# Will this change to a Trainium2 kernel pass its check?

The kernel runs 3 model parts in a row (beit, qwen317, starcoder3) on the 8 cores of one Trainium2 chip. It is written with Tile and Bass and kept as a source tree under src/, which a build step joins into one file. The check builds it, runs it in the instruction-level simulator with the race detector on, and compares the outputs with a reference. The source before the change passes.

## The change

~~~diff
--- a/src/beit/attn.py
+++ b/src/beit/attn.py
@@ -1,6 +1,6 @@
 from src.beit import load
 from src.beit.config import ORDER, TILES
-from src.common import exchange, stream
+from src.common import clock, consts, exchange, stream
 from src.common.kit import ACT, FREE, MAX
 UNITS = 2 * TILES
 SEMS = ("a_s", "a_max", "a_exp", "a_rec", "a_pt", "a_pd", "a_pa", "a_av", "a_mix", "a_sent")
@@ -9,6 +9,9 @@
     return (s["a_pa"], (u + 1) // 4) if u % 4 == 3 else (s["a_pd"], u + 1 - (u + 1) // 4)
 def pe(k):
     nc, s, p, pT, v = k.nc.tensor, k.sem, k.sb("b_p"), k.sb("b_pT"), k.sb("b_v")
+    for pack in (1, 2):
+        consts.pe(k, pack)
+    clock.spin(k, 3, 6)
     nc.wait_ge(s["l_qe"], 2 * TILES)
     nc.wait_ge(s["l_ve"], TILES)
     stream.landed(k, nc, load.TOEP)
@@ -17,6 +20,8 @@
     for u in range(UNITS):
         r = u % 2
         nc.wait_ge(s["a_exp"], u + 1)
+        if u == 0:
+            nc.wait_ge(s["c_d"], consts.VECS[2])
         if u >= 2:
             nc.wait_ge(*emptied(s, u - 2))
         t = k.bank_bf(4 + r)
--- a/src/beit/fold.py
+++ b/src/beit/fold.py
@@ -10,14 +10,14 @@
         stream.landed(k, engine, load.WQKV + m)
 def scale_pool(k):
     nc, s = k.nc.gpsimd, k.sem
-    nc.wait_ge(s["c_d"], VECS)
+    nc.wait_ge(s["c_d"], VECS[0])
     ready(k, nc)
     for j in range(FT):
         if j not in ON_ACT:
             nc.tensor_scalar(k.sb("b_wf")[:, j, :], k.sb("b_wqkv")[:, j, :], column(k, "beit_g_a", j), 0.0, MUL, ADD).then_inc(s["w_pool"], 1)
 def scale_act(k):
     nc, s = k.nc.scalar, k.sem
-    nc.wait_ge(s["c_d"], VECS)
+    nc.wait_ge(s["c_d"], VECS[0])
     ready(k, nc)
     for j in ON_ACT:
         nc.activation(k.sb("b_wf")[:, j, :], k.sb("b_wqkv")[:, j, :], ACT.Copy, scale=column(k, "beit_g_a", j)).then_inc(s["w_act"], 1)
@@ -36,7 +36,7 @@
     nc.matmul(k.bank(2)[:, 0:128], k.sb("b_one")[0:1, :], k.sb("b_vrow")[0:1, :], start=True, stop=True).then_inc(s["w_b"], 1)
 def first_dve(k):
     nc, s = k.nc.vector, k.sem
-    nc.wait_ge(s["c_d"], VECS)
+    nc.wait_ge(s["c_d"], VECS[0])
     nc.tensor_copy(k.sb("b_bab")[:], column(k, "beit_b_a", 0, 8)).then_inc(s["w_d"], 1)
     nc.memset(k.sb("b_one")[0:1, :], 1.0)
 def bias_dve(k):
--- a/src/beit/ln1.py
+++ b/src/beit/ln1.py
@@ -1,6 +1,6 @@
 from src.beit import fold, load
 from src.beit.config import FT, TILES
-from src.common import stream
+from src.common import clock, consts, stream
 from src.common.counts import ROOT_LN1, STAT_LN1
 from src.common.kit import ACT, ADD, MUL, SUB
 SEMS = ("l_st", "l_hn", "l_tr", "l_ev", "l_qk", "l_v", "l_qe", "l_ve")
@@ -20,6 +20,9 @@
             nc.reciprocal(rs[:, n : n + 1], rs[:, n : n + 1]).then_inc(s["flip"], 1)
             nc.wait_ge(s["flip"], ROOT_LN1 + n + 1)
             nc.tensor_scalar(h[:, n, :], x[:, n, :], mv[:, n, 0:1], rs[:, n : n + 1], SUB, MUL).then_inc(s["l_hn"], 1)
+        if i == 0:
+            consts.vecs_dve(k, 0)
+            fold.first_dve(k)
         if i == 1:
             fold.bias_dve(k)
         if i == 2:
@@ -62,6 +65,9 @@
             t.then_inc(s["l_tr"], 1)
         if i == 0:
             fold.bias_pe(k)
+            clock.spin(k, 7, 4)
+        if i == TILES:
+            clock.spin(k, 3, 4)
         if i >= 1:
             n = i - 1
             if n == 0:
--- a/src/beit/load.py
+++ b/src/beit/load.py
@@ -27,7 +27,7 @@
     return k.ins[name][:, :].rearrange("(j p) c -> p j c", p=128)
 def small_dve(k):
     nc, s = k.nc.vector, k.sem["b_pre"]
-    nc.wait_ge(k.sem["c_d"], VECS)
+    nc.wait_ge(k.sem["c_d"], VECS[1])
     nc.tensor_copy(k.sb("b_lsmT")[:], column(k, "beit_ls_m", 0, 8)).then_inc(s, 1)
     nc.tensor_tensor(k.sb("b_bdl")[:], column(k, "beit_b_down", 0, 8), column(k, "beit_ls_m", 0, 8), MUL).then_inc(s, 1)
 
--- a/src/beit/oproj.py
+++ b/src/beit/oproj.py
@@ -29,6 +29,7 @@
             t.then_inc(s["o_p"], 1)
 def residual_pool(k):
     nc, s, xb = k.nc.gpsimd, k.sem["o_xb"], k.sb("b_xb")
+    nc.wait_ge(k.sem["l_ve"], TILES)
     for n in range(7):
         stream.landed(k, nc, load.SMALL + n)
     nc.tensor_tensor(xb[:], k.sb("b_bo")[:], k.sb("b_lsa")[:], MUL).then_inc(s, 1)
--- a/src/beit/plan.py
+++ b/src/beit/plan.py
@@ -6,7 +6,7 @@
                        ("b_wup", (128, 8, 512), BF), ("b_wdown", (128, 4, 1024), BF))
     folded, _ = stack(W1 + 35_328, ("b_wf", (128, 8, 384), BF), ("b_bvb", (128, 128), F32), ("b_vrow", (1, 128), F32), ("b_one", (1, 128), F32), ("b_bab", (128, 8), BF),
                       ("b_kb", (128, 1), F32))
-    packs, _ = stack(ACTS + 40_960, ("vec_rows0", (128, 128), BF), ("vec_rows1", (128, 128), BF))
+    packs, _ = stack(ACTS + 40_960, ("vec_rows0", (128, 128), BF), ("vec_rows1", (128, 128), BF), ("vec_rows2", (128, 128), BF))
     first, _ = stack(ACTS, ("b_x", (128, 5, 1024), BF), ("b_hT", (128, 8, 640), BF))
     attn, end = stack(ACTS + 20_480, ("b_qT", (128, 640), BF), ("b_kT", (128, 640), BF), ("b_v", (128, 5, 128), BF),
                       ("b_p", (128, 2, 640), BF), ("b_pT", (128, 2, 640), BF), ("b_mix", (128, 5, 128), BF))
--- a/src/common/consts.py
+++ b/src/common/consts.py
@@ -1,17 +1,17 @@
 from concourse import mybir
 from src.common.kit import ADD, BF, F32, FREE
 PACKS = (
-    (("beit_g_a", 8), ("beit_b_a", 8), ("beit_b_q", 1), ("beit_b_k", 1), ("beit_g_m", 8), ("beit_b_m", 8), ("beit_b_up", 4),
-     ("beit_b_down", 8), ("beit_ls_m", 8)),
+    (("beit_g_a", 8), ("beit_b_a", 8), ("beit_b_q", 1), ("beit_b_k", 1)),
+    (("beit_g_m", 8), ("beit_b_m", 8), ("beit_b_up", 4), ("beit_b_down", 8), ("beit_ls_m", 8)),
     (("qwen317_g_a", 16), ("qwen317_g_m", 16), ("starcoder3_g_m", 24), ("starcoder3_b_m", 24), ("starcoder3_b_up", 6)),
 )
 WIDTH = tuple(sum(n for _, n in pack) for pack in PACKS)
-SEMS = ("c_pool", "c_d", "c_v0", "c_v1", "c_p")
-VECS = 10
+SEMS = ("c_pool", "c_d", "c_v0", "c_v1", "c_v2", "c_p")
+VECS = (7, 11, 12)
 MASKED = -1e30
 def rows():
     return [("ident", (128, 128), BF), ("flip", (128, 128), BF), ("pick", (128, 16), BF), ("spread", (128, 240), BF), ("ident32", (128, 128), F32), ("ones", (128, 128), BF),
-            ("vecs0", (128, WIDTH[0]), F32), ("vecs1", (128, WIDTH[1]), F32),
+            *((f"vecs{p}", (128, w), F32) for p, w in enumerate(WIDTH)),
             ("mask", (128, 128), BF), ("warm", (128, 8), F32), ("ones32", (128, 1), F32), ("twos32", (128, 1), F32), ("eps6", (128, 1), F32), ("eps5", (128, 1), F32)]
 def column(k, name, j, n=1):
     for p, pack in enumerate(PACKS):
@@ -21,44 +21,41 @@
                 return k.sb(f"vecs{p}")[:, at + j : at + j + n]
             at += count
     raise KeyError(name)
-def loads_act(k):
-    for p, pack in enumerate(PACKS):
-        at = 0
-        k.nc.scalar.wait_ge(k.sem["c_pool"], p + 1)
-        for name, n in pack:
-            src = k.ins[name][:].rearrange("(j f) -> j f", f=128)
-            k.nc.scalar.dma_start(out=k.sb(f"vec_rows{p}")[at : at + n, :], in_=src).then_inc(k.sem[f"c_v{p}"], 16)
-            at += n
+def loads(k, engine, p):
+    at = 0
+    for name, n in PACKS[p]:
+        src = k.ins[name][:].rearrange("(j f) -> j f", f=128)
+        engine.dma_start(out=k.sb(f"vec_rows{p}")[at : at + n, :], in_=src).then_inc(k.sem[f"c_v{p}"], 16)
+        at += n
 def pool(k):
     nc, s = k.nc.gpsimd, k.sem["c_pool"]
-    for p in range(2):
-        nc.memset(k.sb(f"vec_rows{p}")[:], 0.0).then_inc(s, 1)
     for name in ("ident", "flip", "mask"):
         nc.memset(k.sb(name)[:], 0.0).then_inc(s, 1)
-    nc.wait_ge(s, 5)
     differ, least = mybir.AluOpType.not_equal, mybir.AluOpType.is_ge
-    for name, step, base, op, fill in (("ident", -1, 0, differ, 1.0), ("flip", 1, -127, differ, 1.0), ("mask", -1, 0, least, MASKED)):
+    for n, (name, step, base, op, fill) in enumerate((("ident", -1, 0, differ, 1.0), ("flip", 1, -127, differ, 1.0), ("mask", -1, 0, least, MASKED))):
         t = k.sb(name)[:]
+        nc.wait_ge(s, n + 1)
         nc.affine_select(out=t, in_=t, pattern=[[step, 128]], compare_op=op, fill=fill, base=base, channel_multiplier=1).then_inc(s, 1)
 def dve(k):
     nc, s = k.nc.vector, k.sem
     for name, value in (("eps6", 1e-6), ("eps5", 1e-5), ("ones", 1.0), ("ones32", 1.0), ("twos32", 2.0), ("spread", 0.0)):
         nc.memset(k.sb(name)[:], value).then_inc(s["c_d"], 1)
+def vecs_dve(k, p):
+    k.nc.vector.wait_ge(k.sem["c_p"], p + 1)
+    k.nc.vector.tensor_copy(k.sb(f"vecs{p}")[:], k.bank_bf(7 - p)[:, 0 : WIDTH[p]]).then_inc(k.sem["c_d"], 1)
 def dve_late(k):
     nc, s, ident = k.nc.vector, k.sem, k.sb("ident")
-    nc.wait_ge(s["c_pool"], 6)
+    nc.wait_ge(s["c_pool"], 4)
     nc.tensor_copy(k.sb("ident32")[:], ident[:]).then_inc(s["c_d"], 1)
     with k.nc.allow_low_precision("sums of zeros and one 1 are exact"):
         nc.tensor_reduce(k.sb("pick")[:], ident[:].rearrange("p (r q) -> p q r", q=16), axis=FREE, op=ADD).then_inc(s["c_d"], 1)
-    nc.wait_ge(s["c_d"], 8)
+    nc.wait_ge(s["c_d"], 9)
     nc.tensor_copy(k.sb("spread")[:, 112:128], k.sb("pick")[:]).then_inc(s["c_d"], 1)
-    for p in range(2):
-        nc.wait_ge(s["c_p"], p + 1)
-        nc.tensor_copy(k.sb(f"vecs{p}")[:], k.bank_bf(6 + p)[:, 0 : WIDTH[p]]).then_inc(s["c_d"], 1)
-def pe(k):
-    nc, s = k.nc.tensor, k.sem
-    nc.wait_ge(s["c_pool"], 6)
-    for p, pack in enumerate(PACKS):
-        nc.wait_ge(s[f"c_v{p}"], 16 * len(pack))
-        nc.transpose(k.bank_bf(6 + p)[:, 0:128], k.sb(f"vec_rows{p}")[:], k.sb("ident")[:]).then_inc(s["c_p"], 1)
+    vecs_dve(k, 1)
+    vecs_dve(k, 2)
+def pe(k, p):
+    nc, s, n = k.nc.tensor, k.sem, WIDTH[p]
+    nc.wait_ge(s["c_pool"], 4)
+    nc.wait_ge(s[f"c_v{p}"], 16 * len(PACKS[p]))
+    nc.transpose(k.bank_bf(7 - p)[:, 0:n], k.sb(f"vec_rows{p}")[0:n, :], k.sb("ident")[0:n, 0:n]).then_inc(s["c_p"], 1)
 
--- a/src/main.py
+++ b/src/main.py
@@ -17,7 +17,6 @@
 from src.qwen import oproj as q_oproj
 from src.qwen import plan as q_plan
 from src.qwen import qkv as q_qkv
-from src.star import load as s_load
 from src.star import mlp as s_mlp
 from src.star import norm as s_norm
 from src.star import plan as s_plan
@@ -50,9 +49,7 @@
         k.y2_all = nc.dram_tensor("y2_all", [256, 3072], BF)
         k.sem = sems.take(tc, LOCAL, REMOTE)
         with tc.tile_critical(name="layers"):
-            stream.issue(k, b_load.loads(k, pid), 0)
-            q_load.small_sp(k)
-            stream.issue(k, q_load.loads(k) + s_load.loads(k), b_load.END)
+            schedule.sp(k, pid)
             schedule.pe(k)
             schedule.act(k)
             schedule.dve(k)
--- a/src/schedule.py
+++ b/src/schedule.py
@@ -5,20 +5,21 @@
 from src.beit import mlp as b_mlp
 from src.beit import oproj as b_oproj
 from src.beit import tail as b_tail
-from src.common import clock, consts, mlp
+from src.common import clock, consts, mlp, stream
 from src.qwen import attn as q_attn
 from src.qwen import load as q_load
 from src.qwen import mlp as q_mlp
 from src.qwen import oproj as q_oproj
 from src.qwen import qkv as q_qkv
+from src.star import load as s_load
 from src.star import mlp as s_mlp
 from src.star import norm as s_norm
 Q, S = q_mlp.M, s_mlp.M
 def pe(k):
-    k.nc.tensor.wait_ge(k.sem["c_pool"], 6)
-    clock.spin(k, 3, 4)
-    consts.pe(k)
-    clock.spin(k, 3, 8)
+    k.nc.tensor.wait_ge(k.sem["c_pool"], 4)
+    clock.spin(k, 3, 6)
+    consts.pe(k, 0)
+    clock.spin(k, 3, 3)
     b_ln1.pe(k)
     b_attn.pe(k)
     b_oproj.pe(k)
@@ -75,7 +76,7 @@
             s_norm.rows_pe(k, 1)
     s_mlp.sum_pe(k, 1)
 def act(k):
-    consts.loads_act(k)
+    consts.loads(k, k.nc.scalar, 0)
     b_ln1.act(k)
     b_attn.act(k)
     b_oproj.act(k)
@@ -129,10 +130,9 @@
     mlp.down_act(k, S, 1)
 def dve(k):
     consts.dve(k)
+    b_ln1.dve(k)
     consts.dve_late(k)
     b_load.small_dve(k)
-    b_fold.first_dve(k)
-    b_ln1.dve(k)
     b_attn.dve(k)
     b_oproj.dve(k)
     for a in range(5):
@@ -214,4 +214,12 @@
     s_mlp.rows_pool(k, 0)
     mlp.down_pool(k, S, 1)
     s_mlp.rows_pool(k, 1)
+def sp(k, pid):
+    beit = b_load.loads(k, pid)
+    stream.issue(k, beit[: b_load.SMALL], 0)
+    consts.loads(k, k.nc.sync, 1)
+    stream.issue(k, beit[b_load.SMALL :], b_load.SMALL)
+    q_load.small_sp(k)
+    consts.loads(k, k.nc.sync, 2)
+    stream.issue(k, q_load.loads(k) + s_load.loads(k), b_load.END)
 
~~~

## Review

The change splits the vector packs into three, moves transposes into attention and alters c_pool, c_d and c_p counts. Which files and lines under src name these semaphores, VECS, the vec_rows tiles or the consts functions?

~~~text
$ grep -rnE 'c_pool|c_d"|c_p"|c_v|VECS|vec_rows|vecs|consts\.|column\(' src
src/qwen/oproj.py:56:    gain = rows.each_token(column(k, "qwen317_g_m", 0, FT), FT)
src/main.py:33:LOCAL = [*stream.names(), *counts.SEMS, *consts.SEMS, *b_load.SEMS, *b_fold.SEMS, *b_ln1.SEMS, *b_attn.SEMS, *b_oproj.SEMS, *b_mlp.SEMS, *b_tail.SEMS, *q_load.SEMS, *q_qkv.SEMS, *q_attn.SEMS, *q_oproj.SEMS,
src/main.py:42:        rows, end = arena.stack(CONSTS, *consts.rows())
src/schedule.py:18:    k.nc.tensor.wait_ge(k.sem["c_pool"], 6)
src/schedule.py:20:    consts.pe(k)
src/schedule.py:78:    consts.loads_act(k)
src/schedule.py:131:    consts.dve(k)
src/schedule.py:132:    consts.dve_late(k)
src/schedule.py:183:    consts.pool(k)
src/common/consts.py:9:SEMS = ("c_pool", "c_d", "c_v0", "c_v1", "c_p")
src/common/consts.py:10:VECS = 10
src/common/consts.py:14:            ("vecs0", (128, WIDTH[0]), F32), ("vecs1", (128, WIDTH[1]), F32),
src/common/consts.py:16:def column(k, name, j, n=1):
src/common/consts.py:21:                return k.sb(f"vecs{p}")[:, at + j : at + j + n]
src/common/consts.py:27:        k.nc.scalar.wait_ge(k.sem["c_pool"], p + 1)
src/common/consts.py:30:            k.nc.scalar.dma_start(out=k.sb(f"vec_rows{p}")[at : at + n, :], in_=src).then_inc(k.sem[f"c_v{p}"], 16)
src/common/consts.py:33:    nc, s = k.nc.gpsimd, k.sem["c_pool"]
src/common/consts.py:35:        nc.memset(k.sb(f"vec_rows{p}")[:], 0.0).then_inc(s, 1)
src/common/consts.py:46:        nc.memset(k.sb(name)[:], value).then_inc(s["c_d"], 1)
src/common/consts.py:49:    nc.wait_ge(s["c_pool"], 6)
src/common/consts.py:50:    nc.tensor_copy(k.sb("ident32")[:], ident[:]).then_inc(s["c_d"], 1)
src/common/consts.py:52:        nc.tensor_reduce(k.sb("pick")[:], ident[:].rearrange("p (r q) -> p q r", q=16), axis=FREE, op=ADD).then_inc(s["c_d"], 1)
src/common/consts.py:53:    nc.wait_ge(s["c_d"], 8)
src/common/consts.py:54:    nc.tensor_copy(k.sb("spread")[:, 112:128], k.sb("pick")[:]).then_inc(s["c_d"], 1)
src/common/consts.py:56:        nc.wait_ge(s["c_p"], p + 1)
src/common/consts.py:57:        nc.tensor_copy(k.sb(f"vecs{p}")[:], k.bank_bf(6 + p)[:, 0 : WIDTH[p]]).then_inc(s["c_d"], 1)
src/common/consts.py:60:    nc.wait_ge(s["c_pool"], 6)
src/common/consts.py:62:        nc.wait_ge(s[f"c_v{p}"], 16 * len(pack))
src/common/consts.py:63:        nc.transpose(k.bank_bf(6 + p)[:, 0:128], k.sb(f"vec_rows{p}")[:], k.sb("ident")[:]).then_inc(s["c_p"], 1)
src/beit/tail.py:47:        op = nc.tensor_tensor(rows.tiles(out[:, n, :]), rows.tiles(k.sb("b_y0T")[:, a, :]), rows.each_token(column(k, "qwen317_g_a", 8 * n, 8), 8), MUL)
src/beit/mlp.py:32:                          bias=column(k, "beit_b_up", m)).then_inc(s["u_g"], 1)
src/beit/plan.py:9:    packs, _ = stack(ACTS + 40_960, ("vec_rows0", (128, 128), BF), ("vec_rows1", (128, 128), BF))
src/beit/fold.py:4:from src.common.consts import VECS, column
src/beit/fold.py:13:    nc.wait_ge(s["c_d"], VECS)
src/beit/fold.py:17:            nc.tensor_scalar(k.sb("b_wf")[:, j, :], k.sb("b_wqkv")[:, j, :], column(k, "beit_g_a", j), 0.0, MUL, ADD).then_inc(s["w_pool"], 1)
src/beit/fold.py:20:    nc.wait_ge(s["c_d"], VECS)
src/beit/fold.py:23:        nc.activation(k.sb("b_wf")[:, j, :], k.sb("b_wqkv")[:, j, :], ACT.Copy, scale=column(k, "beit_g_a", j)).then_inc(s["w_act"], 1)
src/beit/fold.py:39:    nc.wait_ge(s["c_d"], VECS)
src/beit/fold.py:40:    nc.tensor_copy(k.sb("b_bab")[:], column(k, "beit_b_a", 0, 8)).then_inc(s["w_d"], 1)
src/beit/fold.py:45:    nc.tensor_scalar(k.sb("b_q8")[:], k.bank(3)[:, 0:1], column(k, "beit_b_q", 0), 0.125, ADD, MUL).then_inc(s["w_d"], 1)
(50 lines in all)
~~~

The grep showed 40 of 50 lines, among them vec_rows0 and vec_rows1 placed at ACTS + 40_960 in beit/plan.py line 9. What other tiles does beit/plan.py place beside the pack rows?

~~~text
$ cat -n src/beit/plan.py | sed -n '1,60p'
1	from src.common.arena import stack
2	from src.common.kit import BF, F32
3	from src.common.layout import ACTS, TAIL, W1
4	def plan():
5	    weights, _ = stack(W1, ("b_toep", (128, 2, 1152), BF), ("b_wqkv", (128, 8, 384), BF), ("b_wo", (128, 8, 1024), BF),
6	                       ("b_wup", (128, 8, 512), BF), ("b_wdown", (128, 4, 1024), BF))
7	    folded, _ = stack(W1 + 35_328, ("b_wf", (128, 8, 384), BF), ("b_bvb", (128, 128), F32), ("b_vrow", (1, 128), F32), ("b_one", (1, 128), F32), ("b_bab", (128, 8), BF),
8	                      ("b_kb", (128, 1), F32))
9	    packs, _ = stack(ACTS + 40_960, ("vec_rows0", (128, 128), BF), ("vec_rows1", (128, 128), BF))
10	    first, _ = stack(ACTS, ("b_x", (128, 5, 1024), BF), ("b_hT", (128, 8, 640), BF))
11	    attn, end = stack(ACTS + 20_480, ("b_qT", (128, 640), BF), ("b_kT", (128, 640), BF), ("b_v", (128, 5, 128), BF),
12	                      ("b_p", (128, 2, 640), BF), ("b_pT", (128, 2, 640), BF), ("b_mix", (128, 5, 128), BF))
13	    assert end == ACTS + 30_720
14	    ring, _ = stack(ACTS + 30_720, ("b_h", (128, 5, 1024), BF))
15	    mlp, _ = stack(ACTS, ("b_h2T_all", (128, 8, 8, 80), BF), ("b_recv", (128, 5, 1024), BF), ("b_part", (128, 5, 1024), BF),
16	                   ("b_hidT", (128, 4, 640), BF), ("b_h2", (80, 1024), BF), ("b_h2T", (128, 8, 80), BF))
17	    keep, end = stack(ACTS + 40_960, ("b_x1", (80, 1024), F32), ("b_xb", (80, 1024), F32), ("b_bo", (80, 1024), BF),
18	                      ("b_lsa", (80, 1024), BF), ("b_mixo", (80, 1024), BF), ("b_mixT", (128, 8, 80), BF), ("b_bv", (128, 128), BF),
19	                      ("b_xown", (80, 1024), BF), ("b_bn", (128, 5, 2, 6), F32), ("b_mv", (128, 5, 2), F32), ("b_rs", (128, 5), F32),
20	                      ("b_nmax", (128, 10), F32), ("b_sum", (128, 10), F32), ("b_rec", (128, 10), F32), ("b_q8", (128, 1), F32),
21	                      ("b_bdl", (128, 8), F32), ("b_lsmT", (128, 8), F32), ("b_xbT", (128, 5, 8, 16), F32), ("b_y0T", (128, 5, 128), BF),
22	                      ("b_ytmp", (128, 2, 8, 16), F32), ("b_ysq", (128, 2, 128), BF), ("b_y0", (128, 5, 128), BF))
23	    assert end <= TAIL, end - ACTS
24	    return weights + packs + folded + first + attn + ring + mlp + keep
~~~

The grep also showed schedule.py lines 18 and 20 as the order to be changed. What order does the PE program have at its start?

~~~text
$ cat -n src/schedule.py | sed -n '1,60p'
1	from src.beit import attn as b_attn
2	from src.beit import fold as b_fold
3	from src.beit import ln1 as b_ln1
4	from src.beit import load as b_load
5	from src.beit import mlp as b_mlp
6	from src.beit import oproj as b_oproj
7	from src.beit import tail as b_tail
8	from src.common import clock, consts, mlp
9	from src.qwen import attn as q_attn
10	from src.qwen import load as q_load
11	from src.qwen import mlp as q_mlp
12	from src.qwen import oproj as q_oproj
13	from src.qwen import qkv as q_qkv
14	from src.star import mlp as s_mlp
15	from src.star import norm as s_norm
16	Q, S = q_mlp.M, s_mlp.M
17	def pe(k):
18	    k.nc.tensor.wait_ge(k.sem["c_pool"], 6)
19	    clock.spin(k, 3, 4)
20	    consts.pe(k)
21	    clock.spin(k, 3, 8)
22	    b_ln1.pe(k)
23	    b_attn.pe(k)
24	    b_oproj.pe(k)
25	    b_mlp.up_pe(k)
26	    for a in range(5):
27	        b_mlp.down_pe(k, a)
28	        if a in (2, 3):
29	            b_tail.reduce_pe(k, a - 2)
30	    q_qkv.pe(k, 0, 0, 16)
31	    for a in (0, 1):
32	        b_tail.square_pe(k, a)
33	    for a in (2, 3, 4):
34	        b_tail.reduce_pe(k, a)
35	    for a in (0, 1):
36	        b_tail.rows_pe(k, a)
37	    q_qkv.pe(k, 1, 0, 8)
38	    q_attn.turn_pe(k, 0)
39	    q_qkv.pe(k, 1, 8, 12)
40	    q_attn.scores_pe(k, 0)
41	    q_qkv.pe(k, 1, 12, 16)
42	    for a in (2, 3, 4):
43	        b_tail.rows_pe(k, a)
44	    q_attn.weights_pe(k, 0)
45	    q_attn.mix_pe(k, 0)
46	    q_oproj.pe(k, 0)
47	    q_attn.turn_pe(k, 1)
48	    q_attn.scores_pe(k, 1)
49	    q_attn.weights_pe(k, 1)
50	    q_attn.mix_pe(k, 1)
51	    q_oproj.pe(k, 1)
52	    for a in (0, 1):
53	        q_oproj.sum_pe(k, a)
54	        q_oproj.square_pe(k, a)
55	    for a in (0, 1):
56	        for u in range(3 * a, 3 * a + 3):
57	            q_mlp.up_pe(k, u)
58	            if u == 4:
59	                s_norm.sum_pe(k, 0)
60	        if a:
~~~

first_dve lives in fold.py, while the diff moves its call into ln1.py. Which semaphores, banks and order does ln1.py use on each engine?

~~~text
$ cat -n src/beit/ln1.py | sed -n '1,80p'
1	from src.beit import fold, load
2	from src.beit.config import FT, TILES
3	from src.common import stream
4	from src.common.counts import ROOT_LN1, STAT_LN1
5	from src.common.kit import ACT, ADD, MUL, SUB
6	SEMS = ("l_st", "l_hn", "l_tr", "l_ev", "l_qk", "l_v", "l_qe", "l_ve")
7	def dve(k):
8	    nc, s = k.nc.vector, k.sem
9	    x, h, bn, mv, rs = k.sb("b_x"), k.sb("b_h"), k.sb("b_bn"), k.sb("b_mv"), k.sb("b_rs")
10	    for i in range(TILES + 4):
11	        if i < TILES:
12	            stream.landed(k, nc, load.X[i])
13	            for c in range(2):
14	                nc.bn_stats(out=bn[:, i, c, :], in_=x[:, i, c * 512 : (c + 1) * 512]).then_inc(s["l_st"], 1)
15	            nc.wait_ge(s["l_st"], 2 * i + 2)
16	            nc.bn_aggr(out=mv[:, i, :], in_=bn[:, i, :, :]).then_inc(s["stat"], 1)
17	        if 1 <= i <= TILES:
18	            n = i - 1
19	            nc.wait_ge(s["root"], ROOT_LN1 + n + 1)
20	            nc.reciprocal(rs[:, n : n + 1], rs[:, n : n + 1]).then_inc(s["flip"], 1)
21	            nc.wait_ge(s["flip"], ROOT_LN1 + n + 1)
22	            nc.tensor_scalar(h[:, n, :], x[:, n, :], mv[:, n, 0:1], rs[:, n : n + 1], SUB, MUL).then_inc(s["l_hn"], 1)
23	        if i == 1:
24	            fold.bias_dve(k)
25	        if i == 2:
26	            fold.value_dve(k)
27	        if i >= 4:
28	            n = i - 4
29	            nc.wait_ge(s["l_v"], n + 1)
30	            if n == 0:
31	                nc.wait_ge(s["w_d"], 5)
32	            nc.tensor_tensor(k.sb("b_v")[:, n, :], k.bank(6 + n % 2)[:, 0:128], k.sb("b_bvb")[:], ADD).then_inc(s["l_ve"], 1)
33	def act(k):
34	    nc, s, hT = k.nc.scalar, k.sem, k.sb("b_hT")
35	    for i in range(TILES + 3):
36	        if i < TILES:
37	            nc.wait_ge(s["stat"], STAT_LN1 + i + 1)
38	            nc.activation(k.sb("b_rs")[:, i : i + 1], k.sb("b_mv")[:, i, 1:2], ACT.Sqrt, bias=k.sb("eps6")[:]).then_inc(s["root"], 1)
39	        if i == 1:
40	            fold.scale_act(k)
41	        if 2 <= i <= TILES + 1:
42	            n = i - 2
43	            nc.wait_ge(s["l_tr"], n + 1)
44	            nc.activation(hT[:, :, n * 128 : (n + 1) * 128], k.bank_bf(n % 2).rearrange("p (j t) -> p j t", j=FT), ACT.Copy).then_inc(s["l_ev"], 1)
45	        if i >= 3:
46	            n = i - 3
47	            ps, at = k.bank(4 + n % 2), slice(n * 128, (n + 1) * 128)
48	            nc.wait_ge(s["l_qk"], 2 * n + 2)
49	            if n == 0:
50	                nc.wait_ge(s["w_d"], 3)
51	            nc.activation(k.sb("b_qT")[:, at], ps[:, 0:128], ACT.Identity, bias=k.sb("b_q8")[:], scale=0.125).then_inc(s["l_qe"], 1)
52	            nc.activation(k.sb("b_kT")[:, at], ps[:, 128:256], ACT.Identity, bias=k.sb("b_kb")[:]).then_inc(s["l_qe"], 1)
53	def pe(k):
54	    nc, s, h, hT, w = k.nc.tensor, k.sem, k.sb("b_h"), k.sb("b_hT"), k.sb("b_wf")
55	    for i in range(TILES + 1):
56	        if i < TILES:
57	            nc.wait_ge(s["l_hn"], i + 1)
58	            if i >= 2:
59	                nc.wait_ge(s["l_ev"], i - 1)
60	            for j in range(FT):
61	                t = nc.transpose(k.bank_bf(i % 2)[:, j * 128 : (j + 1) * 128], h[:, i, j * 128 : (j + 1) * 128], k.sb("ident")[:])
62	            t.then_inc(s["l_tr"], 1)
63	        if i == 0:
64	            fold.bias_pe(k)
65	        if i >= 1:
66	            n = i - 1
67	            if n == 0:
68	                nc.wait_ge(s["w_pool"], FT - len(fold.ON_ACT))
69	                nc.wait_ge(s["w_act"], len(fold.ON_ACT))
70	            nc.wait_ge(s["l_ev"], n + 1)
71	            if n >= 2:
72	                nc.wait_ge(s["l_qe"], 2 * (n - 1))
73	                nc.wait_ge(s["l_ve"], n - 1)
74	            at = slice(n * 128, (n + 1) * 128)
75	            for m in range(3):
76	                for j in range(FT):
77	                    wj, hj = w[:, j, m * 128 : (m + 1) * 128], hT[:, j, at]
78	                    out = k.bank(6 + n % 2)[:, 0:128] if m == 2 else k.bank(4 + n % 2)[:, m * 128 : (m + 1) * 128]
79	                    mm = nc.matmul(out, hj if m == 2 else wj, wj if m == 2 else hj, start=j == 0, stop=j == FT - 1)
80	                mm.then_inc(s["l_v" if m == 2 else "l_qk"], 1)
~~~

The plan lines place vec_rows at ACTS + 40_960, where b_x1 starts too, so vec_rows2 adds bytes 512 to 767 of b_x1. The hazards are b_x1 written before the late transposes, banks 7, 6, 5 shared with LN1 and attention, and the counts of c_d. Who writes b_x1 and after which waits?

~~~text
$ cat -n src/beit/oproj.py | sed -n '1,75p'
1	from src.beit import load
2	from src.beit.config import FT, OWN, TILES
3	from src.common import exchange, stream
4	from src.common.consts import column
5	from src.common.counts import ROOT_LN2, STAT_LN2
6	from src.common.kit import ACT, ADD, MUL, SUB
7	SEMS = ("o_p", "o_d", "o_a", "o_xb", "h_sent")
8	RESIDUAL = 13
9	REMOTE = ("h_in0", "h_in1", "h_in2", "h_in3")
10	HALF = FT // 2
11	PIECE = 2
12	def pe(k):
13	    nc, s, ident, mixo, h2 = k.nc.tensor, k.sem, k.sb("ident"), k.sb("b_mixo"), k.sb("b_h2")
14	    nc.wait_ge(s["a_in"], exchange.LANDED * TILES)
15	    turn(nc, (k.bank_bf(0), k.bank_bf(1)), mixo, ident, s["o_p"])
16	    nc.wait_ge(s["o_d"], 1)
17	    nc.wait_ge(s["o_a"], 1)
18	    for n in range(2):
19	        for j in range(FT):
20	            if n == 0 and j % HALF == 0:
21	                stream.landed(k, nc, load.WO + j // HALF)
22	            mm = nc.matmul(k.bank(2 + n)[0:OWN, :], k.sb("b_mixT")[:, j, :], k.sb("b_wo")[:, j, n * 512 : (n + 1) * 512], start=j == 0, stop=j == FT - 1)
23	        mm.then_inc(s["o_p"], 1)
24	    turn(nc, (k.bank_bf(4), k.bank_bf(5)), h2, ident, s["o_p"], ((s["o_d"], 9), (s["o_a"], 2)))
25	    nc.wait_ge(s["o_d"], 6)
26	    for j in range(FT):
27	        t = nc.transpose(k.bank(6 + j // HALF)[:, j % HALF * OWN : (j % HALF + 1) * OWN], k.sb("b_x1")[:, j * 128 : (j + 1) * 128], k.sb("ident32")[0:OWN, 0:OWN])
28	        if j % HALF == HALF - 1:
29	            t.then_inc(s["o_p"], 1)
30	def residual_pool(k):
31	    nc, s, xb = k.nc.gpsimd, k.sem["o_xb"], k.sb("b_xb")
32	    for n in range(7):
33	        stream.landed(k, nc, load.SMALL + n)
34	    nc.tensor_tensor(xb[:], k.sb("b_bo")[:], k.sb("b_lsa")[:], MUL).then_inc(s, 1)
35	    nc.wait_ge(s, 1)
36	    nc.tensor_tensor(xb[:], xb[:], k.sb("b_xown")[:], ADD).then_inc(s, 1)
37	def turn(nc, banks, src, ident, done, ready=None):
38	    for j in range(FT):
39	        if ready and j % HALF == 0:
40	            nc.wait_ge(*ready[j // HALF])
41	        t = nc.transpose(banks[j // HALF][:, j % HALF * OWN : (j % HALF + 1) * OWN], src[:, j * 128 : (j + 1) * 128], ident[0:OWN, 0:OWN])
42	        if j % HALF == HALF - 1:
43	            t.then_inc(done, 1)
44	def dve(k):
45	    nc, s, x1, xb = k.nc.vector, k.sem, k.sb("b_x1"), k.sb("b_xb")
46	    bn, mv, rs = k.sb("b_bn")[0:OWN], k.sb("b_mv")[0:OWN], k.sb("b_rs")[0:OWN]
47	    nc.wait_ge(s["o_p"], 1)
48	    nc.tensor_copy(k.sb("b_mixT")[:, 0:HALF, :], k.bank_bf(0)[:, 0 : HALF * OWN].rearrange("p (j t) -> p j t", t=OWN)).then_inc(s["o_d"], 1)
49	    nc.wait_ge(s["o_xb"], 2)
50	    for n in range(2):
51	        at = slice(n * 512, (n + 1) * 512)
52	        nc.wait_ge(s["o_p"], 3 + n)
53	        nc.tensor_tensor(x1[:, at], k.bank(2 + n)[0:OWN, :], k.sb("b_lsa")[:, at], MUL).then_inc(s["o_d"], 1)
54	        nc.wait_ge(s["o_d"], 3 * n + 2)
55	        nc.tensor_tensor(x1[:, at], x1[:, at], xb[:, at], ADD).then_inc(s["o_d"], 1)
56	        nc.wait_ge(s["o_d"], 3 * n + 3)
57	        nc.bn_stats(out=bn[:, 0, n, :], in_=x1[:, at]).then_inc(s["o_d"], 1)
58	    nc.wait_ge(s["o_d"], 7)
59	    nc.bn_aggr(out=mv[:, 0, :], in_=bn[:, 0, :, :]).then_inc(s["stat"], 1)
60	    nc.wait_ge(s["root"], ROOT_LN2 + 1)
61	    nc.reciprocal(rs[:, 0:1], rs[:, 0:1]).then_inc(s["flip"], 1)
62	    nc.wait_ge(s["flip"], ROOT_LN2 + 1)
63	    nc.scalar_tensor_tensor(rs[:, 1:2], mv[:, 0, 0:1], -1.0, rs[:, 0:1], MUL, MUL).then_inc(s["o_d"], 1)
64	    nc.tensor_scalar(k.sb("b_h2")[:, 0:512], x1[:, 0:512], mv[:, 0, 0:1], rs[:, 0:1], SUB, MUL).then_inc(s["o_d"], 1)
65	    nc.wait_ge(s["o_p"], 5)
66	    for j in range(HALF):
67	        nc.tensor_scalar(k.sb("b_h2T")[:, j, :], k.bank_bf(4)[:, j * OWN : (j + 1) * OWN], column(k, "beit_g_m", j), column(k, "beit_b_m", j), MUL, ADD).then_inc(s["o_d"], 1)
68	    for h in range(2):
69	        nc.wait_ge(s["o_p"], 7 + h)
70	        src = k.bank(6 + h)[:, 0 : HALF * OWN].rearrange("p (j a q) -> p a j q", j=HALF, q=16)
71	        out = k.sb("b_xbT")[:, :, h * HALF : (h + 1) * HALF, :]
72	        for a in range(TILES):
73	            bias = k.sb("b_bdl")[:, h * HALF : (h + 1) * HALF].unsqueeze(2).to_broadcast([128, HALF, 16])
74	            nc.tensor_tensor(out[:, a, :, :], src[:, a, :, :], bias, ADD).then_inc(s["o_d"], 1)
75	def act(k):
~~~

The oproj lines show b_x1 written on DVE after o_p 3, which PE raises after attention. LN1 line 78 puts tile 4's V in bank 6 and tile 3's Q and K in bank 5, while the new pack transposes target the same banks before the l_qe and l_ve waits. Do the SP loads of packs 1 and 2 stand behind any wait that covers those reads?

~~~text
$ cat -n src/beit/load.py | sed -n '1,70p'
1	import concourse.bass as bass
2	from src.beit.config import ORDER, SLOT, TILES
3	from src.common.consts import VECS, column
4	from src.common.kit import ADD, MUL
5	WQKV, BV, SMALL, TOEP, WO, WUP, WDOWN, END = 2, 8, 9, 16, 17, 19, 20, 21
6	X = (0, 1, 5, 6, 7)
7	SEMS = ("b_pre",)
8	def loads(k, pid):
9	    x, wq = k.ins["beit_x"], k.sb("b_wqkv")
10	    tiles = [(k.sb("b_x")[:, i, :], x[i * 128 : (i + 1) * 128, :], None) for i in range(TILES)]
11	    weights = [(wq[:, :, n * 128 : (n + 1) * 128], rows(k, f"beit_w_{name}"), None) for n, name in enumerate(("q", "k", "v"))]
12	    out = tiles[:2] + weights + tiles[2:]
13	    out.append((k.sb("b_bv")[:], k.ins["beit_b_v"][:].partition_broadcast(128), None))
14	    out += [(k.sb(name)[:], k.ins[src][:].partition_broadcast(80), None) for name, src in (("b_bo", "beit_b_o"), ("b_lsa", "beit_ls_a"))]
15	    for i in ORDER:
16	        a = SLOT[i]
17	        out.append((k.sb("b_xown")[a * 16 : (a + 1) * 16, :], x[bass.ds(pid * 16 + i * 128, 16), :], None))
18	    bias = k.ins["beit_pos_bias"]
19	    out.append((k.sb("b_toep")[:], bass.AP(bias[:, :].tensor, 0, [[1, 128], [1279, 2], [1, 1152]]), None))
20	    wo = rows(k, "beit_w_o")
21	    out += [(k.sb("b_wo")[:, j : j + 4, :], wo[:, j : j + 4, :], None) for j in (0, 4)]
22	    out.append((k.sb("b_wup")[:], rows(k, "beit_w_up"), None))
23	    out.append((k.sb("b_wdown")[:], rows(k, "beit_w_down"), (("l_qe", 2 * TILES), ("l_ve", TILES))))
24	    assert len(out) == END
25	    return out
26	def rows(k, name):
27	    return k.ins[name][:, :].rearrange("(j p) c -> p j c", p=128)
28	def small_dve(k):
29	    nc, s = k.nc.vector, k.sem["b_pre"]
30	    nc.wait_ge(k.sem["c_d"], VECS)
31	    nc.tensor_copy(k.sb("b_lsmT")[:], column(k, "beit_ls_m", 0, 8)).then_inc(s, 1)
32	    nc.tensor_tensor(k.sb("b_bdl")[:], column(k, "beit_b_down", 0, 8), column(k, "beit_ls_m", 0, 8), MUL).then_inc(s, 1)
~~~

The load lines show that only the WDOWN entry, number 20, carries waits (l_qe 10 and l_ve 5); it stands before pack 2 on SP, while the pack 1 loads follow the first nine entries, which carry none. Where are stream.issue, landed, bank, bank_bf and spin defined?

~~~text
$ grep -rnE 'def (issue|landed|bank|bank_bf|spin|names|stack|take|sb)\b' src
src/common/clock.py:1:def spin(k, bank, count):
src/common/kit.py:14:    def sb(self, name):
src/common/kit.py:16:    def bank(self, b, n=1):
src/common/kit.py:18:    def bank_bf(self, b, n=1):
src/common/arena.py:17:def stack(offset, *rows):
src/common/stream.py:2:def names():
src/common/stream.py:4:def issue(k, loads, first):
src/common/stream.py:12:def landed(k, engine, n):
src/common/sems.py:2:def take(tc, local, remote):
src/beit/tail.py:17:def bank(k, a):
~~~

The grep placed issue and landed in stream.py, bank and bank_bf in kit.py and spin in clock.py. Does issue add waits of its own beyond the third field of each entry?

~~~text
$ cat -n src/common/stream.py | sed -n '1,30p'
1	from src.common.sems import RING
2	def names():
3	    return [f"ring{n}" for n in range(RING)]
4	def issue(k, loads, first):
5	    sp = k.nc.sync
6	    for n, (out, src, credit) in enumerate(loads, first):
7	        if n >= RING:
8	            sp.wait_ge(k.sem[f"ring{n % RING}"], 16 * (n // RING))
9	        for name, count in credit or ():
10	            sp.wait_ge(k.sem[name], count)
11	        sp.dma_start(out=out, in_=src).then_inc(k.sem[f"ring{n % RING}"], 16)
12	def landed(k, engine, n):
13	    engine.wait_ge(k.sem[f"ring{n % RING}"], 16 * (n // RING + 1))
~~~

Issue waits for the load RING entries earlier. The bank mapping decides whether the pack in bank 6 shares bytes with LN1's V in bank 6. How do bank and bank_bf cut the PSUM memory?

~~~text
$ cat -n src/common/kit.py | sed -n '1,40p'
1	from concourse import mybir
2	BF = mybir.dt.bfloat16
3	F32 = mybir.dt.float32
4	ADD, SUB, MUL = mybir.AluOpType.add, mybir.AluOpType.subtract, mybir.AluOpType.mult
5	POW, MAX = mybir.AluOpType.pow, mybir.AluOpType.max
6	FREE = mybir.AxisListType.X
7	ACT = mybir.ActivationFunctionType
8	CORES = 8
9	GROUP = [list(range(CORES))]
10	class Kit:
11	    def __init__(self, tc, ins, outs, arena):
12	        self.tc, self.nc, self.ins, self.outs, self.arena = tc, tc.nc, ins, outs, arena
13	        self.sem = {}
14	    def sb(self, name):
15	        return self.arena.tensors[name]
16	    def bank(self, b, n=1):
17	        return self.arena.psum[:, b * 512 : (b + n) * 512]
18	    def bank_bf(self, b, n=1):
19	        return self.bank(b, n).bitcast(BF)
20	    def warm(self, name, n):
21	        self.nc.scalar.activation(self.sb("warm")[:, n : n + 1], self.sb("eps6")[:], getattr(ACT, name))
~~~

bank and bank_bf share the same PSUM words. The diff adds spins with arguments 7 and 3. What does spin write, which operands does it read, and does it wait on anything?

~~~text
$ cat -n src/common/clock.py | sed -n '1,20p'
1	def spin(k, bank, count):
2	    ident = k.sb("ident")[:]
3	    for _ in range(count):
4	        k.nc.tensor.matmul(k.bank(bank), ident, ident.unsqueeze(1).to_broadcast([128, 4, 128]), start=True, stop=True)
~~~

spin writes its whole bank without a wait. The new attention prologue comes before the l_qe and l_ve waits. What does attn.py do in each engine's program, and which banks and waits does it use?

~~~text
$ cat -n src/beit/attn.py | sed -n '1,80p'
1	from src.beit import load
2	from src.beit.config import ORDER, TILES
3	from src.common import exchange, stream
4	from src.common.kit import ACT, FREE, MAX
5	UNITS = 2 * TILES
6	SEMS = ("a_s", "a_max", "a_exp", "a_rec", "a_pt", "a_pd", "a_pa", "a_av", "a_mix", "a_sent")
7	REMOTE = ("a_in",)
8	def emptied(s, u):
9	    return (s["a_pa"], (u + 1) // 4) if u % 4 == 3 else (s["a_pd"], u + 1 - (u + 1) // 4)
10	def pe(k):
11	    nc, s, p, pT, v = k.nc.tensor, k.sem, k.sb("b_p"), k.sb("b_pT"), k.sb("b_v")
12	    nc.wait_ge(s["l_qe"], 2 * TILES)
13	    nc.wait_ge(s["l_ve"], TILES)
14	    stream.landed(k, nc, load.TOEP)
15	    scores(k, 0)
16	    scores(k, 1)
17	    for u in range(UNITS):
18	        r = u % 2
19	        nc.wait_ge(s["a_exp"], u + 1)
20	        if u >= 2:
21	            nc.wait_ge(*emptied(s, u - 2))
22	        t = k.bank_bf(4 + r)
23	        for c in range(TILES):
24	            tr = nc.transpose(t[:, c * 128 : (c + 1) * 128], p[:, r, c * 128 : (c + 1) * 128], k.sb("ident")[:])
25	        tr.then_inc(s["a_pt"], 1)
26	        if u + 2 < UNITS:
27	            scores(k, u + 2)
28	        nc.wait_ge(*emptied(s, u))
29	        if u >= 2:
30	            nc.wait_ge(s["a_mix"], u - 1)
31	        for c in range(TILES):
32	            mm = nc.matmul(k.bank(6 + r)[:, 0:64], pT[:, r, c * 128 : (c + 1) * 128], v[:, c, r * 64 : r * 64 + 64], start=c == 0, stop=c == TILES - 1)
33	        mm.then_inc(s["a_av"], 1)
34	def scores(k, u):
35	    nc, i, r = k.nc.tensor, ORDER[u // 2], u % 2
36	    ps, at, u0 = k.bank(2 * r, 2), slice(r * 64, r * 64 + 64), 512 - 128 * i
37	    for lo, hi in ((0, 512), (512, 640)):
38	        nc.matmul(ps[:, lo:hi], k.sb("flip")[:], k.sb("b_toep")[:, r, u0 + lo : u0 + hi], start=True, stop=False)
39	        mm = nc.matmul(ps[:, lo:hi], k.sb("b_qT")[at, i * 128 : (i + 1) * 128], k.sb("b_kT")[at, lo:hi], start=False, stop=True)
40	    mm.then_inc(k.sem["a_s"], 1)
41	def dve(k):
42	    nc, s = k.nc.vector, k.sem
43	    for u in range(UNITS + 1):
44	        if u < UNITS:
45	            nc.wait_ge(s["a_s"], u + 1)
46	            nc.tensor_reduce(k.sb("b_nmax")[:, u : u + 1], k.bank(2 * (u % 2), 2)[:, 0:640], axis=FREE, op=MAX, negate=True).then_inc(s["a_max"], 1)
47	        if u >= 1:
48	            n = u - 1
49	            nc.wait_ge(s["a_exp"], n + 1)
50	            nc.reciprocal(k.sb("b_rec")[:, n : n + 1], k.sb("b_sum")[:, n : n + 1]).then_inc(s["a_rec"], 1)
51	            if n % 4 != 3:
52	                nc.wait_ge(s["a_pt"], n + 1)
53	                if n >= 2:
54	                    nc.wait_ge(s["a_av"], n - 1)
55	                nc.tensor_copy(k.sb("b_pT")[:, n % 2, :], k.bank_bf(4 + n % 2)[:, 0:640]).then_inc(s["a_pd"], 1)
56	def act(k):
57	    nc, s = k.nc.scalar, k.sem
58	    for u in range(UNITS + 2):
59	        if u < UNITS:
60	            nc.wait_ge(s["a_max"], u + 1)
61	            if u >= 2:
62	                nc.wait_ge(s["a_pt"], u - 1)
63	            nc.activation(k.sb("b_p")[:, u % 2, :], k.bank(2 * (u % 2), 2)[:, 0:640], ACT.Exp, bias=k.sb("b_nmax")[:, u : u + 1],
64	                          accum_out=k.sb("b_sum")[:, u : u + 1]).then_inc(s["a_exp"], 1)
65	        if 1 <= u <= UNITS and u % 4 == 0:
66	            n = u - 1
67	            nc.wait_ge(s["a_pt"], n + 1)
68	            nc.wait_ge(s["a_av"], n - 1)
69	            nc.activation(k.sb("b_pT")[:, 1, :], k.bank_bf(5)[:, 0:640], ACT.Copy).then_inc(s["a_pa"], 1)
70	        if u >= 2:
71	            n = u - 2
72	            nc.wait_ge(s["a_av"], n + 1)
73	            nc.wait_ge(s["a_rec"], n + 1)
74	            nc.activation(k.sb("b_mix")[:, n // 2, n % 2 * 64 : n % 2 * 64 + 64], k.bank(6 + n % 2)[:, 0:64], ACT.Copy,
75	                          scale=k.sb("b_rec")[:, n : n + 1]).then_inc(s["a_mix"], 1)
76	def pool(k):
77	    for a in range(TILES):
78	        k.nc.gpsimd.wait_ge(k.sem["a_mix"], 2 * a + 2)
79	        exchange.scatter(k, k.sb("b_mixo")[a * 16 : (a + 1) * 16, :], k.sb("b_mix")[:, a, :], "R (S q) f -> S q (R f)", "a_in", "a_sent")
~~~

attn.py lines 12 and 13 hold the l_qe and l_ve waits which the new transposes precede. The bank that the last tile uses depends on TILES, which ln1.py imports from src/beit/config.py. What value does it have?

~~~text
$ cat -n src/beit/config.py | sed -n '1,12p'
1	T, D, HEADS, DH, FF = 640, 1024, 2, 64, 512
2	TILES, FT, MT = T // 128, D // 128, FF // 128
3	EPS = 1e-6
4	OWN = 80
5	ORDER = (3, 4, 0, 1, 2)
6	SLOT = {tile: a for a, tile in enumerate(ORDER)}
7	EARLY = 2
8	EARLY_ROWS = 16 * EARLY
~~~

Config line 1 gives T 640, so TILES is 5 and tile 4's V is in bank 6. The PE write to bank 6 and the DVE read after l_v 5 stay unordered by any printed wait.

## Verdict

1. The change puts pack 0 in bank 7, pack 1 in bank 6 and pack 2 in bank 5, and moves packs 1 and 2 to the start of attn.pe, before its waits for l_qe 10 and l_ve 5 (lines 12 and 13).
2. Before, both transposes preceded b_ln1.pe (schedule.py lines 20 and 22) and DVE emptied them before LN1.
3. Bank 6: TILES is 5, so V of tile 4 goes to bank 6 (ln1.py line 78) and DVE reads it after l_v 5 (lines 29 to 32). PE's last l_ve wait in ln1.py is for 3 (line 73). The pack 1 transpose waits only for c_pool 4 and c_v1, and SP loads pack 1 after entries 0 to 8, which carry no credits. Nothing orders that PE write after the DVE read. This hazard should fire.
4. Bank 5: ACT reads tile 3's Q and K there. Pack 2 follows WDOWN on SP, whose credit is l_qe 10 and l_ve 5 (load.py line 23), so c_v2 covers it. This hazard is closed.
5. Bank 7: DVE reads pack 0 before l_hn 1, which PE awaits before the spin. This hazard is closed.
6. Counts: c_d runs 6, 7, 8, 9, 10, 11, 12, matching VECS.
7. b_x1 is written after o_p 3, later on PE. This hazard is closed.

Forecast: data race.

## The check

~~~text
tile_stack_beit_qwen317_starcoder3.py: 34 modules, 1552 lines
E   concourse.bass_interp.WorkerRaceCondition: Worker process crashed during simulation: 1 (exit code 1), 2 (exit code 1), 3 (exit code 1), 4 (exit code 1), 5 (exit code 1), 6 (exit code 1), 7 (exit code 1), 8 (exit code 1)
E   Worker 1 raised bass_rust.PsumBankConflict: PSUM bank conflict (core 0): DVE READ(psum_all) and the earlier PE WRITE(psum_all) both use PSUM bank 6, partitions 0-31, and nothing orders them: the earlier instruction is PE instruction #204 and engine DVE is only synchronized with PE instructions through #203. Two engines may not access one 2048-byte PSUM bank within the same 32-partition quadrant at the same time, reads included and whether or not their bytes overlap (here partitions 0-127 on PE and 0-127 on DVE): the bank is one single-ported RAM per partition and the hardware does not arbitrate. On trn2 the NEFF runs to completion and NRT reports TRAINIUM_NC_ERROR_TYPE_PSUM_COLLISION (NRT_EXEC_COMPLETED_WITH_ERR, code 1004), a colliding read can return corrupted data and a colliding Activation or DVE write is mostly dropped; measured for every pairing of a PE write, an Activation read or write and a DVE read or write in one block, clean across quadrants and across banks. Order the two with a semaphore wait, or put them on different banks. (neuron-cc's scheduler fences such pairs,
E   Prior Instruction I-588 :  PE Matmult wait:S[c_v1]>=80 out=[dt.bfloat16@psum_all_set+6144:[[8192, 128], [1, 36]]] in=[dt.bfloat16@timed_kernel/ident_95_set:[[128, 36], [1, 36]], dt.bfloat16@timed_kernel/vec_rows1_116_set:[[128, 36], [1, 128]]] start_tensor_calc=True stop_tensor_calc=True is_transpose=True tile_size=(64, 128) tile_position=(0, 0)  update:S[c_p]++1 layer=timed_kernel
E   Current Instruction I-2485 : DVE TensorTensor wait:S[l_v]>=5 out=[dt.bfloat16@timed_kernel/b_v_128_set+512:[[640, 128], [1, 128]]] in=[dt.float32@psum_all_set+3072:[[4096, 128], [1, 128]], dt.float32@timed_kernel/b_bvb_119_set:[[128, 128], [1, 128]]] op=AluOpType.add  update:S[l_ve]++1 layer=timed_kernel
E   Prior WRITE AP: PhysicalAccessPattern(ap=[[8192, 128], [1, 36]], offset=6144, dtype=dt.bfloat16, dynamic_ap_info=None, memref='psum_all', memsetref='psum_all_set', shape_register=None, bass_ap=None)
E   Current READ AP: PhysicalAccessPattern(ap=[[4096, 128], [1, 128]], offset=3072, dtype=dt.float32, dynamic_ap_info=None, memref='psum_all', memsetref='psum_all_set', shape_register=None, bass_ap=None)
E   Prior Instruction Traceback:
E     File "test_sim_stack_beit_qwen317_starcoder3.py", line 1161, in test_tile_stack_beit_qwen317_starcoder3
E       _rtest()
E     File "test_sim_stack_beit_qwen317_starcoder3.py", line 867, in test_tile_stack_beit_qwen317_starcoder3
E       _ret = tile_stack_beit_qwen317_starcoder3_kernel(tc, ins, outs)
E     File "src/main.py:53, in tile_stack_beit_qwen317_starcoder3_kernel
E       schedule__pe(k)
E     File "src/schedule.py:24, in schedule__pe
E       beit_attn__pe(k)
E     File "src/beit/attn.py:13, in beit_attn__pe
E       common_consts__pe(k, pack)
E     File "src/common/consts.py:60, in common_consts__pe
E       nc.transpose(k.bank_bf(7 - p)[:, 0:n], k.sb(f"vec_rows{p}")[0:n, :], k.sb("ident")[0:n, 0:n]).then_inc(s["c_p"], 1)
E   Current Instruction Traceback:
E     File "test_sim_stack_beit_qwen317_starcoder3.py", line 1161, in test_tile_stack_beit_qwen317_starcoder3
E       _rtest()
E     File "test_sim_stack_beit_qwen317_starcoder3.py", line 867, in test_tile_stack_beit_qwen317_starcoder3
E       _ret = tile_stack_beit_qwen317_starcoder3_kernel(tc, ins, outs)
E     File "src/main.py:55, in tile_stack_beit_qwen317_starcoder3_kernel
E       schedule__dve(k)
E     File "src/schedule.py:133, in schedule__dve
E       beit_ln1__dve(k)
E     File "src/beit/ln1.py:35, in beit_ln1__dve
E       nc.tensor_tensor(k.sb("b_v")[:, n, :], k.bank(6 + n % 2)[:, 0:128], k.sb("b_bvb")[:], common_kit__ADD).then_inc(s["l_ve"], 1)
E   (The other workers' errors are in this exception's `raised`, and on stderr.)
1 failed
~~~

## Finding the cause

The check reported PsumBankConflict on bank 6 between the pack 1 transpose on PE and the DVE read behind l_v 5, the pair that the verdict named. The open question for this patch is whether placing the l_qe and l_ve waits ahead of the late transposes removes the conflict without opening a cycle or another report.

The message names PE instruction 204, the pack 1 transpose into bank 6 that waits for c_v1 80, and the DVE TensorTensor at ln1.py that waits for l_v 5 and reads the same bank. Tile 4 puts V in bank 6 through k.bank(6 + n % 2), and DVE is synchronized with PE only through 203, the matmul that raises l_v 5. The change set it off with the loop over packs 1 and 2 in attn.pe, placed ahead of nc.wait_ge(s["l_ve"], TILES), and with consts.pe writing bank 7 - p. The pack 1 loads on SP carry no LN1 credit, so PE could overwrite the V sums before DVE had read them. Before the change the transposes stood ahead of LN1.

~~~diff
--- a/src/beit/attn.py
+++ b/src/beit/attn.py
@@ -9,11 +9,11 @@
     return (s["a_pa"], (u + 1) // 4) if u % 4 == 3 else (s["a_pd"], u + 1 - (u + 1) // 4)
 def pe(k):
     nc, s, p, pT, v = k.nc.tensor, k.sem, k.sb("b_p"), k.sb("b_pT"), k.sb("b_v")
+    nc.wait_ge(s["l_qe"], 2 * TILES)
+    nc.wait_ge(s["l_ve"], TILES)
     for pack in (1, 2):
         consts.pe(k, pack)
     clock.spin(k, 3, 6)
-    nc.wait_ge(s["l_qe"], 2 * TILES)
-    nc.wait_ge(s["l_ve"], TILES)
     stream.landed(k, nc, load.TOEP)
     scores(k, 0)
     scores(k, 1)
~~~

The check likely passes: PE writes banks 6 and 5 after DVE and ACT have emptied them, and neither l_ve 5 nor l_qe 10 depends on packs 1 and 2. A report on the flip or mask fills, which c_pool 4 does not count, is the less likely outcome.

~~~text
tile_stack_beit_qwen317_starcoder3.py: 34 modules, 1552 lines
Relative error of output 0 in the simulator: 3.368e-03
Relative error of output 1 in the simulator: 4.776e-03
Relative error of output 2 in the simulator: 5.353e-03
1 passed
~~~

The fix was run again with one part left out at a time (lines of the changed kernel):
- src/beit/attn.py:12: needed; without it: E   concourse.bass_interp.WorkerRaceCondition: Worker process crashed during simulation: 1 (exit code 1), 2 (exit code 1), 3 (exit code 1), 4 (exit code 1), 5 (exit code 1), 6 (exit code 1), 7 (exit c
- src/beit/attn.py:15: not needed, the check passes without it.

What is left of the fix, which passes:

~~~diff
--- a/src/beit/attn.py
+++ b/src/beit/attn.py
@@ -9,6 +9,8 @@
     return (s["a_pa"], (u + 1) // 4) if u % 4 == 3 else (s["a_pd"], u + 1 - (u + 1) // 4)
 def pe(k):
     nc, s, p, pT, v = k.nc.tensor, k.sem, k.sb("b_p"), k.sb("b_pT"), k.sb("b_v")
+    nc.wait_ge(s["l_qe"], 2 * TILES)
+    nc.wait_ge(s["l_ve"], TILES)
     for pack in (1, 2):
         consts.pe(k, pack)
     clock.spin(k, 3, 6)
~~~

## Why

The change moves the transposes of packs 1 and 2 to the start of attn.pe in src/beit/attn.py, ahead of its l_qe and l_ve waits. Pack 1 goes to PSUM bank 6, where LN1 puts V of tile 4. DVE reads that V after l_v 5, but the transpose's own waits, c_pool 4 and c_v1, do not cover the read. The check reported PsumBankConflict between these two instructions. With l_qe 10 and l_ve 5 awaited ahead of the transposes, the check passed; with that pair left out, it ended in WorkerRaceCondition again. The runs do not isolate either wait; by the source, l_ve counts the DVE reads of V.

On bank 6, a pack transpose held when DVE copied it out before LN1, or when it stood behind the l_qe 10 and l_ve 5 waits, and failed with neither.

Read before the verdict: src/beit/plan.py:1-60, src/schedule.py:1-60, src/beit/ln1.py:1-80, src/beit/oproj.py:1-75, src/beit/load.py:1-70, src/common/stream.py:1-30, src/common/kit.py:1-40, src/common/clock.py:1-20, src/beit/attn.py:1-80, src/beit/config.py:1-12.
